# Will this change to a Trainium2 kernel pass its check?

The kernel runs 3 model parts in a row (internlm, longf, tinymoe) on the 8 cores of one Trainium2 chip. It is written with Tile and Bass and kept as a source tree under src/, which a build step joins into one file. The check builds it, runs it in the instruction-level simulator with the race detector on, and compares the outputs with a reference. The source before the change passes.

## The change

~~~diff
--- a/src/common/stream.py
+++ b/src/common/stream.py
@@ -8,7 +8,7 @@
     src: Any
     queue: str = "sync"
 class Stream:
-    def __init__(self, tc, marks, ring=12, soft=6):
+    def __init__(self, tc, marks, ring=12, soft=5):
         self.tc, self.nc, self.marks, self.count = tc, tc.nc, marks, 0
         self.hard = cycle([tc.alloc_semaphore(f"stream_{n}") for n in range(ring)])
         self.soft = cycle([tc.alloc_semaphore(f"soft_{n}") for n in range(soft)])
--- a/src/internlm/attention.py
+++ b/src/internlm/attention.py
@@ -4,7 +4,6 @@
 from src.common.types import BF16, F32, P
 from src.internlm.config import HEAD, QUERIES, SCALE, TILES
 BANK_TILES = 4
-LATER = (TILES - 1,)
 def score(k, plan, i, g):
     ring = k.pairs if i < BANK_TILES else k.wide
     out = ring.take("score", [P, i + 1, P], F32)
@@ -14,32 +13,30 @@
         k.nc.tensor.matmul(out[:, first:last, :], lhsT=query, rhs=keys[:, first:last, :], start=True, stop=last <= i)
     chain(k.nc, out[:, i, :], [(k.consts.ident[:], k.consts.upto[:])], start=False)
     return out
-def score_heads(k, plan, i):
-    plan.scores[i] = [score(k, plan, i, g)[:].rearrange("t j r -> t (j r)") for g in range(QUERIES)]
 def begin_weights(k, plan, i):
+    scores = [score(k, plan, i, g)[:].rearrange("t j r -> t (j r)") for g in range(QUERIES)]
     tiles = plan.weighted[i] = [plan.weights.take() for _ in range(QUERIES)]
     flat = [t[:].rearrange("t j r -> t (j r)")[:, : (i + 1) * P] for t in tiles]
     plan.scored[i] = flat, plan.small.take()[:]
-    exponents(k.nc, flat, plan.scores[i], SCALE, plan.scored[i][1])
+    exponents(k.nc, flat, scores, SCALE, plan.scored[i][1])
 def end_weights(k, plan, i):
     normalize(k.nc, *plan.scored[i])
 def weigh(k, plan, i):
-    score_heads(k, plan, i)
     begin_weights(k, plan, i)
     end_weights(k, plan, i)
-def flip_weights(k, plan, i, engines=("dve", "act")):
+def flip_weights(k, plan, i):
     count = i + 1
     turned = plan.weightsT.take()
-    for g, engine in enumerate(engines):
-        bank = (k.flips if i in LATER else k.turns).take("turn", [P, count, P], BF16)
+    turns = k.pairs if count == TILES else k.turns
+    for g, engine in enumerate(("dve", "act")):
+        bank = turns.take("turn", [P, count, P], BF16)
         flip(k.nc, bank, [plan.weighted[i][g][:, j, :] for j in range(count)], k.consts.ident)
         copy(k.nc, engine, turned[:, :count, g, :], bank[:])
     plan.weighted[i] = turned
-def mix_values(k, plan, i):
-    out = (k.sums if i in LATER else k.mixes).take("mix", [HEAD, QUERIES, P], F32)
+def mix_values(k, link, plan, i):
+    out = (k.sums if i == TILES - 1 else k.mixes).take("mix", [HEAD, QUERIES, P], F32)
     chain(k.nc, out[:], [(plan.v[:, j, :], plan.weighted[i][:, j]) for j in range(i + 1)])
-    plan.mixed[i] = plan.mix.take()
-    copy(k.nc, "act", plan.mixed[i][:], out[:])
-def gather_heads(link, plan, i):
-    link.gather(plan.mix_all[i][:], plan.mixed[i][:], "R e g t -> S e R g t")
+    mix = plan.mix.take()
+    copy(k.nc, "act", mix[:], out[:])
+    link.gather(plan.mix_all[i][:], mix[:], "R e g t -> S e R g t")
 
--- a/src/internlm/loads.py
+++ b/src/internlm/loads.py
@@ -2,10 +2,10 @@
 from src.common.types import P
 from src.internlm.config import ANGLE_PARTS, CHUNKS, QUERIES, STEPS, TILES, WEIGHTS
 from src.internlm.tokens import far_columns, near_columns
-def projection_loads(k, plan, c, weights):
+def projection_loads(k, plan, c):
     size = STEPS // CHUNKS
-    for w in weights:
-        tile, src = plan.w[c][w], k.ins[f"internlm_{WEIGHTS[w][0]}"][:, :].rearrange("(p s) n -> p s n", s=STEPS)
+    for (name, _), tile in zip(WEIGHTS, plan.w[c]):
+        src = k.ins[f"internlm_{name}"][:, :].rearrange("(p s) n -> p s n", s=STEPS)
         yield Load(tile, tile[:], src[:, c * size : (c + 1) * size, :])
 def angle_loads(k, plan, part):
     rows = slice(ANGLE_PARTS[part][0] * P, (ANGLE_PARTS[part][-1] + 1) * P)
@@ -15,13 +15,11 @@
     x = [Load(plan.x[i], plan.x[i][:], k.ins["internlm_x"][i * P : (i + 1) * P, :]) for i in range(TILES)]
     yield Load(plan.gain_row, plan.gain_row[:], k.ins["internlm_g_a"][:].unsqueeze(0), "scalar")
     yield x[0]
-    yield from projection_loads(k, plan, 0, (1, 2))
+    yield from projection_loads(k, plan, 0)
     yield x[1]
-    yield from projection_loads(k, plan, 1, (1, 2))
     yield from angle_loads(k, plan, 0)
+    yield from projection_loads(k, plan, 1)
     yield x[2]
-    yield from projection_loads(k, plan, 0, (0,))
-    yield from projection_loads(k, plan, 1, (0,))
     yield from angle_loads(k, plan, 1)
     yield from x[3:]
 def output_loads(k, plan, core):
--- a/src/internlm/plan.py
+++ b/src/internlm/plan.py
@@ -7,11 +7,12 @@
         a = k.arena
         tiles = range(TILES)
         self.x = [a.sbuf("x", [P, WIDTH], BF16, C + 4096 * i, "load-attn1") for i in tiles]
-        s, self.w = k.area(C + 20_480, C + 36_864), [[None] * len(WEIGHTS) for _ in range(CHUNKS)]
-        for w in (1, 2, 0):
-            for c in range(CHUNKS):
-                name, width = WEIGHTS[w]
-                self.w[c][w] = s.take(name, [P, STEPS // CHUNKS, width], BF16, "load-attn1")
+        size, at, self.w = STEPS // CHUNKS, C + 20_480, []
+        for c in range(CHUNKS):
+            self.w.append([])
+            for name, width in WEIGHTS:
+                self.w[c].append(a.sbuf(name, [P, size, width], BF16, at, "load-attn1"))
+                at += size * width * 2
         self.xT = Ring(a, "xT", [P, STEPS, P], BF16, D, 2, "attn1")
         self.mix_all = [a.sbuf("mix_all", [P, CORES, QUERIES, P], BF16, GATHERED + 4096 * i, "load-proj1") for i in tiles]
         s = k.area(D + 28_672, D + 36_864)
@@ -45,8 +46,7 @@
         self.weightsT = s.ring("weightsT", [P, TILES, QUERIES, P], BF16, 1, "attn1")
         self.small = s.ring("small", [P, 4, QUERIES], F32, 4, "attn1")
         self.mix = s.ring("mix", [P, QUERIES, P], BF16, 3, "attn1")
-        self.scaled, self.flipped, self.projected, self.raws, self.heads = {}, {}, {}, {}, {}
-        self.scores, self.scored, self.weighted, self.mixed = {}, {}, {}, {}
+        self.scaled, self.flipped, self.projected, self.heads, self.scored, self.weighted = {}, {}, {}, {}, {}, {}
     def angles_of(self, i):
         part = next(n for n, tiles in enumerate(ANGLE_PARTS) if i in tiles)
         return [t[:, i - ANGLE_PARTS[part][0], :] for t in self.angles[part]]
--- a/src/internlm/qkv.py
+++ b/src/internlm/qkv.py
@@ -1,44 +1,37 @@
 from src.common.evac import copy, scaled
 from src.common.pe import flip
 from src.common.types import ALU, BF16, F32, P
-from src.internlm.config import CHUNKS, HEAD, QKV, STEPS, TURNED, WEIGHTS
-SIZE = STEPS // CHUNKS
-def spot(weight):
-    at = sum(width for _, width in WEIGHTS[:weight])
-    return slice(at, at + WEIGHTS[weight][1])
-def open_bank(k, plan, i):
-    plan.projected[i] = k.heads.take("qkv", [P, QKV], F32)
-def project(k, plan, i, chunk, weights, start, stop):
-    out, xT = plan.projected[i], plan.flipped[i]
-    for n in range(SIZE):
-        for w in weights:
-            first, last = (n, w) == (0, weights[0]), (n, w) == (SIZE - 1, weights[-1])
-            rhs = plan.w[chunk][w][:, n, :]
-            lhsT = xT[:, chunk * SIZE + n, :]
-            k.nc.tensor.matmul(out[:, spot(w)], lhsT=lhsT, rhs=rhs, start=start and first, stop=stop and last, skip_group_check=True)
-def scale_heads(k, plan, i, heads=range(TURNED)):
-    some, root, qkv = slice(heads[0], heads[-1] + 1), plan.root[:, i : i + 1], plan.projected[i]
-    raw = plan.raws[i] = plan.raw.take()
-    wide = qkv[:, heads[0] * HEAD : (heads[-1] + 1) * HEAD]
-    scaled(k.nc, "act", raw[:, some].rearrange("t h e -> t (h e)"), wide, root)
-    if heads[-1] == TURNED - 1:
-        scaled(k.nc, "act", plan.v[:, i, :], qkv[:, TURNED * HEAD :], root)
-def turn_heads(k, plan, i, heads=range(TURNED)):
-    nc, count, some = k.nc, len(heads), slice(heads[0], heads[-1] + 1)
-    raw, part, qk = plan.raws[i], plan.part.take(), plan.qk.take()
-    views = (raw[:, some], part[:, 0, some], part[:, 1, some], qk[:, some])
-    pairs, straight, crossed, out = (t.rearrange("t h (two e) -> t h two e", two=2) for t in views)
+from src.internlm.config import CHUNKS, HEAD, QKV, STEPS, TURNED
+def project(k, plan, i, steps):
+    if steps[0] == 0:
+        plan.projected[i] = k.heads.take("qkv", [P, QKV], F32)
+    out, xT, size = plan.projected[i], plan.flipped[i], STEPS // CHUNKS
+    for s in steps:
+        at = 0
+        for tile in plan.w[s // size]:
+            width = tile.shape[-1]
+            start, stop = (s, at) == (0, 0), s == STEPS - 1 and at + width == QKV
+            rhs = tile[:, s % size, :]
+            k.nc.tensor.matmul(out[:, at : at + width], lhsT=xT[:, s, :], rhs=rhs, start=start, stop=stop, skip_group_check=True)
+            at += width
+def turn_heads(k, plan, i):
+    nc = k.nc
+    root, qkv = plan.root[:, i : i + 1], plan.projected[i]
+    raw, part, qk = plan.raw.take(), plan.part.take(), plan.qk.take()
+    scaled(nc, "act", raw[:].rearrange("t h e -> t (h e)"), qkv[:, 0 : TURNED * HEAD], root)
+    scaled(nc, "act", plan.v[:, i, :], qkv[:, TURNED * HEAD :], root)
+    pairs, straight, crossed, out = (t.rearrange("t h (two e) -> t h two e", two=2) for t in (raw[:], part[:, 0], part[:, 1], qk[:]))
     cos, sin = plan.angles_of(i)
-    cos = cos.unsqueeze(1).unsqueeze(1).to_broadcast([P, count, 2, HEAD // 2])
-    sin = sin.unsqueeze(1).to_broadcast([P, count, HEAD // 2])
+    cos = cos.unsqueeze(1).unsqueeze(1).to_broadcast([P, TURNED, 2, HEAD // 2])
+    sin = sin.unsqueeze(1).to_broadcast([P, TURNED, HEAD // 2])
     nc.vector.tensor_tensor(straight, pairs, cos, ALU.mult)
     for half in range(2):
         nc.vector.tensor_tensor(crossed[:, :, half, :], pairs[:, :, 1 - half, :], sin, ALU.mult)
     for half, op in enumerate((ALU.subtract, ALU.add)):
         nc.vector.tensor_tensor(out[:, :, half, :], straight[:, :, half, :], crossed[:, :, half, :], op)
     plan.heads[i] = qk
-def flip_heads(k, plan, i, heads=range(TURNED)):
-    bank = k.flips.take("flip", [P, len(heads), P], BF16)
-    flip(k.nc, bank, [plan.heads[i][:, h, :] for h in heads], k.consts.ident)
-    copy(k.nc, "dve", plan.qkT[:, i, heads[0] : heads[-1] + 1], bank[:])
+def flip_heads(k, plan, i):
+    bank = k.flips.take("flip", [P, TURNED, P], BF16)
+    flip(k.nc, bank, [plan.heads[i][:, h, :] for h in range(TURNED)], k.consts.ident)
+    copy(k.nc, "dve", plan.qkT[:, i], bank[:])
 
--- a/src/internlm/tokens.py
+++ b/src/internlm/tokens.py
@@ -19,8 +19,9 @@
     plan.scaled[i] = plan.xg.take()
     k.nc.vector.tensor_tensor(plan.scaled[i][:], plan.x[i][:], plan.gain[:], ALU.mult)
 def statistics(k, plan, i, core):
-    mean_square(k.nc, plan.mean_square[:, i : i + 1], plan.x[i][:], WIDTH, plan.junk.take()[:])
-    inverse_root(k.nc, plan.root[:, i : i + 1], plan.mean_square[:, i : i + 1], EPS, k.consts.half[:])
+    one = slice(i, i + 1)
+    mean_square(k.nc, plan.mean_square[:, one], plan.x[i][:], WIDTH, plan.junk.take()[:])
+    inverse_root(k.nc, plan.root[:, one], plan.mean_square[:, one], EPS, k.consts.half[:])
     k.nc.gpsimd.tensor_copy(plan.x_near[:, i, :], plan.x[i][:, near_columns(core)])
     k.nc.gpsimd.tensor_copy(plan.x_far[:, i, :], plan.x[i][:, far_columns(core)])
 def flip_tokens(k, plan, i):
--- a/src/schedule.py
+++ b/src/schedule.py
@@ -9,6 +9,7 @@
 from src.internlm import output as output1
 from src.internlm import qkv as qkv1
 from src.internlm import tokens as tokens1
+from src.internlm.config import STEPS as STEPS1
 from src.internlm.config import TILES as TILES1
 from src.internlm.plan import Plan as Plan1
 from src.longf import attention as attention2
@@ -24,6 +25,7 @@
 from src.tinymoe import tokens as tokens3
 from src.tinymoe.pipeline import Pipeline
 from src.tinymoe.plan import Plan as Plan3
+QUARTER = STEPS1 // 4
 LATER_SENDS = 13
 class Schedule:
     def __init__(self, k):
@@ -47,29 +49,20 @@
         self.connect([t[:] for t in self.one.mix_all[:-1] + [self.one.y_near[i] for i in (1, 2, 3)]], 2 * TILES1 - 3, spare=LATER_SENDS)
     def internlm(self):
         k, p = self.k, self.one
-        def kv(i, c):
-            if c == 0:
-                qkv1.open_bank(k, p, i)
-            qkv1.project(k, p, i, c, (1, 2), c == 0, False)
-        def q(i, c):
-            qkv1.project(k, p, i, c, (0,), False, c == 1)
         return {
             "load_w_o": lambda: self.load(loads1.output_loads(k, p, self.pool_core)),
             "stats": lambda i: tokens1.statistics(k, p, i, self.pool_core),
             "flip": lambda i: tokens1.flip_tokens(k, p, i),
             "spread_gain": lambda: tokens1.spread_gain(k, p),
             "scale": lambda i: tokens1.scale_tokens(k, p, i),
-            "kv": kv,
-            "q": q,
-            "raise_heads": lambda i: qkv1.scale_heads(k, p, i),
+            "project": lambda i, q: qkv1.project(k, p, i, range(q * QUARTER, (q + 1) * QUARTER)),
             "turn": lambda i: qkv1.turn_heads(k, p, i),
             "flip_heads": lambda i: qkv1.flip_heads(k, p, i),
             "weigh": lambda i: attention1.weigh(k, p, i),
             "begin_weights": lambda i: attention1.begin_weights(k, p, i),
             "end_weights": lambda i: attention1.end_weights(k, p, i),
-            "flip_weights": lambda i, *engines: attention1.flip_weights(k, p, i, engines or ("dve", "act")),
-            "score": lambda i: attention1.score_heads(k, p, i),
-            "mix": lambda i: (attention1.mix_values(k, p, i), attention1.gather_heads(self.link, p, i)),
+            "flip_weights": lambda i: attention1.flip_weights(k, p, i),
+            "mix": lambda i: attention1.mix_values(k, self.link, p, i),
             "near_out": lambda i: output1.project_near(k, self.link, p, i),
             "far_out": lambda i: output1.project_far(k, p, i),
             "send_far": lambda: output1.send_far(self.link, p),
--- a/src/score.py
+++ b/src/score.py
@@ -10,11 +10,8 @@
 spread_gain = step("spread_gain")
 scale = step("scale")
 load_w_o = step("load_w_o")
-kv = step("kv")
-q = step("q")
-raise_heads = step("raise_heads")
+project = step("project")
 turn = step("turn")
-score = step("score")
 flip_heads = step("flip_heads")
 weigh = step("weigh")
 flip_weights = step("flip_weights")
@@ -66,13 +63,14 @@
 load_lower = step("load_lower")
 INTERNLM = (
     spread_gain(), wake(20), scale(0), flip(0), stats(0), load_biases(), load_rows(),
-    kv(0, 0), scale(1), flip(1), stats(1), kv(0, 1), scale(2), kv(1, 0), kv(1, 1), flip(2), q(0, 0), q(0, 1), raise_heads(0), turn(0),
-    load_w_o(), stats(2), load_heads(), q(1, 0), scale(3), flip_heads(0), weigh(0), q(1, 1), raise_heads(1), turn(1), stats(3),
-    kv(2, 0), kv(2, 1), flip_heads(1), flip_weights(0), flip(3), weigh(1), mix(0), q(2, 0), scale(4), q(2, 1), raise_heads(2), turn(2),
-    stats(4), late_consts(),
-    kv(3, 0), flip_heads(2), flip_weights(1), kv(3, 1), mix(1), weigh(2), flip(4), q(3, 0), q(3, 1), raise_heads(3), turn(3),
-    flip_weights(2), kv(4, 0), flip_heads(3), mix(2), weigh(3), kv(4, 1), q(4, 0), q(4, 1), flip_weights(3), raise_heads(4), turn(4), mix(3),
-    near_out(1), flip_heads(4), score(4), begin_weights(4), near_out(2), end_weights(4), near_out(3),
+    project(0, 0), project(0, 1), scale(1), flip(1), stats(1), scale(2), project(0, 2), project(0, 3), turn(0), load_w_o(), stats(2),
+    load_heads(), project(1, 0), project(1, 1), flip(2), project(1, 2), scale(3), flip_heads(0), weigh(0), project(1, 3),
+    turn(1), stats(3),
+    project(2, 0), project(2, 1), flip_heads(1), flip_weights(0), flip(3), weigh(1), mix(0), project(2, 2), scale(4),
+    project(2, 3), turn(2), stats(4), late_consts(),
+    project(3, 0), flip_heads(2), flip_weights(1), project(3, 1), mix(1), weigh(2), flip(4), project(3, 2), project(3, 3),
+    turn(3), flip_weights(2), project(4, 0), flip_heads(3), mix(2), weigh(3), project(4, 1), project(4, 2), project(4, 3),
+    flip_weights(3), turn(4), mix(3), near_out(1), flip_heads(4), begin_weights(4), near_out(2), end_weights(4), near_out(3),
 )
 CROSSING = (
     links(0), near_consts(), flip2(0), project2(0), flip2(1), flip_heads2(0), project2(1), flip2(2), mark(1),
~~~

## Review

The change shrinks the soft semaphore ring in src/common/stream.py from 6 to 5, reorders the loads and the placement of the projection weights, and merges the projection steps. Which files make up the source tree around these modules?

~~~text
$ wc -l src/*
    1 src/NAME
  206 src/build.py
   64 src/common/arena.py
   41 src/common/consts.py
   11 src/common/evac.py
   25 src/common/exchange.py
   30 src/common/first.py
   13 src/common/memory.py
   41 src/common/norms.py
   11 src/common/order.py
   15 src/common/pe.py
   29 src/common/program.py
    7 src/common/rows.py
   15 src/common/softmax.py
   23 src/common/stream.py
   11 src/common/types.py
   44 src/internlm/attention.py
   17 src/internlm/config.py
   30 src/internlm/loads.py
   46 src/internlm/output.py
   52 src/internlm/plan.py
   43 src/internlm/qkv.py
   32 src/internlm/tokens.py
   63 src/longf/attention.py
   23 src/longf/config.py
   34 src/longf/loads.py
   81 src/longf/near.py
   85 src/longf/own.py
   19 src/longf/params.py
   62 src/longf/plan.py
   14 src/longf/qkv.py
   11 src/longf/tokens.py
   11 src/main.py
  189 src/schedule.py
   97 src/score.py
   10 src/tinymoe/config.py
   33 src/tinymoe/experts.py
   18 src/tinymoe/loads.py
   25 src/tinymoe/output.py
   37 src/tinymoe/pipeline.py
   43 src/tinymoe/plan.py
   49 src/tinymoe/tokens.py
 1711 total
~~~

The list shows 1711 lines, with src/common/stream.py of 23 lines and src/common/arena.py of 64 lines. The soft ring of semaphores is the smallest edit and may be the most dangerous. How does Stream use the soft semaphores, and which loads take one?

~~~text
$ cat -n src/common/stream.py | sed -n '1,23p'
1	from dataclasses import dataclass
2	from itertools import cycle, groupby
3	from typing import Any
4	@dataclass(frozen=True)
5	class Load:
6	    tile: Any
7	    out: Any
8	    src: Any
9	    queue: str = "sync"
10	class Stream:
11	    def __init__(self, tc, marks, ring=12, soft=6):
12	        self.tc, self.nc, self.marks, self.count = tc, tc.nc, marks, 0
13	        self.hard = cycle([tc.alloc_semaphore(f"stream_{n}") for n in range(ring)])
14	        self.soft = cycle([tc.alloc_semaphore(f"soft_{n}") for n in range(soft)])
15	    def load(self, loads, mark=None):
16	        for _, group in groupby(loads, key=lambda load: id(load.tile)):
17	            group = [(next(self.soft if load.queue == "gpsimd" else self.hard), load) for load in group]
18	            self.count += 1
19	            with self.tc.tile_critical(name=f"load_{self.count}", done={(sem, 16): [load.tile] for sem, load in group}):
20	                if mark is not None:
21	                    self.marks.hold(getattr(self.nc, group[0][1].queue), mark)
22	                for sem, load in group:
23	                    getattr(self.nc, load.queue).dma_start(out=load.out, in_=load.src).then_inc(sem, 16)
~~~

Stream shows that gpsimd loads draw from the soft ring (line 17) and that each load adds 16 to its semaphore with a done entry (lines 19 and 23). The changed flip_weights(4) moves from the flips ring to the pairs ring. Hazards now named: a soft semaphore reused early, a PSUM bank shared. Where are the PSUM rings placed and who makes them?

~~~text
$ cat -n src/common/program.py | sed -n '1,29p'
1	from src.common.arena import END, SMALL, Area, Arena, Banks
2	from src.common.consts import Consts
3	from src.common.order import Marks
4	from src.common.stream import Stream
5	CONSTANTS_END = SMALL + 1312
6	class Program:
7	    def __init__(self, tc, ins, outs, stack):
8	        self.tc, self.nc, self.ins, self.outs = tc, tc.nc, ins, outs
9	        self.arena = Arena(tc, stack)
10	        self.consts = Consts(self.nc, Area(self.arena, SMALL, CONSTANTS_END))
11	        self.marks = Marks(tc)
12	        self.stream = Stream(tc, self.marks)
13	        self.flips = Banks(self.arena, [0, 1])
14	        self.spread = Banks(self.arena, [2, 3, 4, 5])
15	        self.pairs = Banks(self.arena, [2, 3])
16	        self.wide = Banks(self.arena, [2, 3, 4, 5], width=2)
17	        self.turns = Banks(self.arena, [5, 4])
18	        self.mixes = Banks(self.arena, [5])
19	        self.heads = Banks(self.arena, [6, 7])
20	        self.outputs = Banks(self.arena, [7])
21	        self.far = Banks(self.arena, [6, 7])
22	        self.near = Banks(self.arena, [2, 3])
23	        self.scores = Banks(self.arena, [4, 5, 0, 1, 4, 5, 4, 5, 4, 5])
24	        self.sums = Banks(self.arena, [6, 7])
25	        self.lifts = Banks(self.arena, [2, 3, 4, 5])
26	        self.lone = Banks(self.arena, [0])
27	        self.own = Banks(self.arena, [0, 4, 5])
28	    def area(self, start=CONSTANTS_END, end=END):
29	        return Area(self.arena, start, end)
~~~

The soft ring is drawn by loads with queue gpsimd, by src/common/stream.py line 17. Which lines of src/ name that queue or build a Load, so that the loads on the soft ring can be counted in order?

~~~text
$ grep -rnE 'gpsimd|Load\(|stream\.load|loads[123]\.' src
src/tinymoe/tokens.py:35:    nc.gpsimd.tensor_tensor(plan.scale[:], plan.scale[:], k.consts.half[:TOKENS, :], ALU.pow)
src/tinymoe/loads.py:5:    yield Load(plan.gates, plan.gates[:], k.ins["tinymoe_gates"][:, :])
src/tinymoe/loads.py:6:    yield Load(plan.gain_raw, plan.gain_raw[:], k.ins["tinymoe_g_m"][:].rearrange("(s p b) -> p s b", p=P, b=2), "gpsimd")
src/tinymoe/loads.py:11:        yield Load(tile, out[:, rows, :], src[:, rows, :])
src/schedule.py:43:        self.k.stream.load(loads, self.mark)
src/schedule.py:45:        self.load(loads1.first_loads(self.k, self.one))
src/schedule.py:46:        self.core, self.pool_core = self.k.nc.sync.partition_id(), self.k.nc.gpsimd.partition_id()
src/schedule.py:57:            "load_w_o": lambda: self.load(loads1.output_loads(k, p, self.pool_core)),
src/schedule.py:118:            "mark_sent": lambda n: k.marks.pass_by(k.nc.gpsimd, n),
src/schedule.py:130:            "load_heads": lambda: self.load(loads2.head_loads(k, p, self.pool_core)),
src/schedule.py:131:            "load_biases": lambda: self.load(loads2.bias_loads(k, p, self.core)),
src/schedule.py:132:            "load_rows": lambda: self.load(loads2.row_loads(k, p)),
src/schedule.py:133:            "load_own": lambda: loads2.load_own_rows(k, p, self.one),
src/schedule.py:169:            "load_small": lambda: self.load(loads3.small_loads(k, p)),
src/schedule.py:170:            "load_lift": lambda x, *which: self.load(loads3.lift_loads(k, p, x, which or (0, 1))),
src/schedule.py:171:            "load_lower": lambda x: self.load(loads3.lower_loads(k, p, x)),
src/internlm/tokens.py:24:    k.nc.gpsimd.tensor_copy(plan.x_near[:, i, :], plan.x[i][:, near_columns(core)])
src/internlm/tokens.py:25:    k.nc.gpsimd.tensor_copy(plan.x_far[:, i, :], plan.x[i][:, far_columns(core)])
src/internlm/loads.py:9:        yield Load(tile, tile[:], src[:, c * size : (c + 1) * size, :])
src/internlm/loads.py:13:        yield Load(tile, tile[:], k.ins[f"internlm_{name}"][rows, :].rearrange("(i p) e -> p i e", p=P))
src/internlm/loads.py:15:    x = [Load(plan.x[i], plan.x[i][:], k.ins["internlm_x"][i * P : (i + 1) * P, :]) for i in range(TILES)]
src/internlm/loads.py:16:    yield Load(plan.gain_row, plan.gain_row[:], k.ins["internlm_g_a"][:].unsqueeze(0), "scalar")
src/internlm/loads.py:30:        yield Load(tile, tile[:], src, "gpsimd")
src/common/stream.py:17:            group = [(next(self.soft if load.queue == "gpsimd" else self.hard), load) for load in group]
src/common/order.py:11:            self.hold(self.tc.nc.gpsimd, n)
src/common/consts.py:7:    nc.gpsimd.affine_select(
src/common/consts.py:20:        nc.gpsimd.memset(self.ident[:], 1.0)
src/common/consts.py:22:        nc.gpsimd.memset(self.owned[:], 0.0)
src/common/consts.py:24:        nc.gpsimd.memset(self.upto[:], 0.0)
src/common/consts.py:26:        nc.gpsimd.memset(self.half[:], -0.5)
src/common/consts.py:27:        nc.gpsimd.memset(self.eighth[:], 1.0 / CORES)
src/common/consts.py:30:        self.nc.gpsimd.memset(self.one[:], 1.0)
src/common/consts.py:31:        self.nc.gpsimd.memset(self.since[:], 0.0)
src/common/norms.py:5:    nc.gpsimd.tensor_scalar_add(out, value, eps)
src/common/norms.py:6:    nc.gpsimd.tensor_tensor(out, out, half, ALU.pow)
src/common/norms.py:14:    nc.gpsimd.tensor_tensor(root, safe, half, ALU.pow)
src/common/norms.py:34:    nc.gpsimd.tensor_tensor(root, var, half, ALU.pow)
src/longf/near.py:14:        nc.gpsimd.memset(pick[:], 1.0)
src/longf/near.py:16:    nc.gpsimd.memset(plan.near_mask[:], 0.0)
src/longf/loads.py:14:        yield Load(plan.w_qkv, plan.w_qkv[:, :, columns], by_step(k.ins[f"longf_w_{name}"][:, mine]), "gpsimd")
(45 lines in all)
~~~

The grep named gpsimd queue loads in src/internlm/loads.py line 30, src/longf/loads.py line 14 and src/tinymoe/loads.py line 6; it listed 40 of 45 lines, so the longf file has more to show. How many loads of the first layer go through the soft ring at load_w_o?

~~~text
$ cat -n src/internlm/loads.py | sed -n '1,30p'
1	from src.common.stream import Load
2	from src.common.types import P
3	from src.internlm.config import ANGLE_PARTS, CHUNKS, QUERIES, STEPS, TILES, WEIGHTS
4	from src.internlm.tokens import far_columns, near_columns
5	def projection_loads(k, plan, c, weights):
6	    size = STEPS // CHUNKS
7	    for w in weights:
8	        tile, src = plan.w[c][w], k.ins[f"internlm_{WEIGHTS[w][0]}"][:, :].rearrange("(p s) n -> p s n", s=STEPS)
9	        yield Load(tile, tile[:], src[:, c * size : (c + 1) * size, :])
10	def angle_loads(k, plan, part):
11	    rows = slice(ANGLE_PARTS[part][0] * P, (ANGLE_PARTS[part][-1] + 1) * P)
12	    for name, tile in zip(("cos", "sin"), plan.angles[part]):
13	        yield Load(tile, tile[:], k.ins[f"internlm_{name}"][rows, :].rearrange("(i p) e -> p i e", p=P))
14	def first_loads(k, plan):
15	    x = [Load(plan.x[i], plan.x[i][:], k.ins["internlm_x"][i * P : (i + 1) * P, :]) for i in range(TILES)]
16	    yield Load(plan.gain_row, plan.gain_row[:], k.ins["internlm_g_a"][:].unsqueeze(0), "scalar")
17	    yield x[0]
18	    yield from projection_loads(k, plan, 0, (1, 2))
19	    yield x[1]
20	    yield from projection_loads(k, plan, 1, (1, 2))
21	    yield from angle_loads(k, plan, 0)
22	    yield x[2]
23	    yield from projection_loads(k, plan, 0, (0,))
24	    yield from projection_loads(k, plan, 1, (0,))
25	    yield from angle_loads(k, plan, 1)
26	    yield from x[3:]
27	def output_loads(k, plan, core):
28	    for tile, columns in ((plan.w_near, near_columns(core)), (plan.w_far, far_columns(core))):
29	        src = k.ins["internlm_w_o"][:, columns].rearrange("(r g p) n -> p r g n", g=QUERIES, p=P)
30	        yield Load(tile, tile[:], src, "gpsimd")
~~~

The listing stopped at line 14 of src/longf/loads.py, at the limit of 40 lines. Which loads there use the gpsimd queue, how many semaphores does each group take, and on which tile do they land?

~~~text
$ cat -n src/longf/loads.py | sed -n '1,34p'
1	import concourse.bass as bass
2	from src.common.first import arms
3	from src.common.stream import Load
4	from src.common.types import ENGINE, P
5	from src.longf.config import HALF, HEAD, HEADS, NORMS, OWN, ROW_DOWN, ROW_NORMS, ROW_O, ROW_QKV, ROWS_A_TILE, TILES, WORKERS
6	from src.longf.tokens import rows_of
7	HEAD_COLUMNS = HEADS * HEAD
8	def by_step(src):
9	    return src.rearrange("(s p) n -> p s n", p=P)
10	def head_loads(k, plan, core):
11	    mine = bass.ds((core % WORKERS) * HEAD_COLUMNS, HEAD_COLUMNS)
12	    for n, name in enumerate("qkv"):
13	        columns = slice(n * HEAD_COLUMNS, (n + 1) * HEAD_COLUMNS)
14	        yield Load(plan.w_qkv, plan.w_qkv[:, :, columns], by_step(k.ins[f"longf_w_{name}"][:, mine]), "gpsimd")
15	def bias_loads(k, plan, core):
16	    k.nc.gpsimd.memset(plan.rows[ROW_QKV : ROW_QKV + 1, 3 * HEAD_COLUMNS :], 0.0)
17	    mine = bass.ds((core % WORKERS) * HEAD_COLUMNS, HEAD_COLUMNS)
18	    for n, name in enumerate("qkv"):
19	        columns = slice(n * HEAD_COLUMNS, (n + 1) * HEAD_COLUMNS)
20	        yield Load(plan.rows, plan.rows[ROW_QKV : ROW_QKV + 1, columns], k.ins[f"longf_b_{name}"][mine].unsqueeze(0))
21	    for row, name in ((ROW_O, "b_o"), (ROW_DOWN, "b_down"), *((ROW_NORMS + n, name) for n, name in enumerate(NORMS))):
22	        yield Load(plan.rows, plan.rows[row : row + 1, :], k.ins[f"longf_{name}"][:].unsqueeze(0))
23	    yield Load(plan.b_up, plan.b_up[:], k.ins["longf_b_up"][:].rearrange("(s p) -> s p", p=P))
24	def row_loads(k, plan):
25	    for name in ("w_o", "w_up", "w_down"):
26	        tile = getattr(plan, name)
27	        yield Load(tile, tile[:], by_step(k.ins[f"longf_{name}"][:, :]))
28	def load_own_rows(k, plan, before):
29	    for rank, _ in arms(k.tc, ENGINE.SP):
30	        for j in range(TILES):
31	            rows = rows_of(before, j)[rank * ROWS_A_TILE : (rank + 1) * ROWS_A_TILE, :]
32	            for h in range(2):
33	                at = h * OWN + j * ROWS_A_TILE
34	                k.nc.sync.dma_start(out=plan.x_own[at : at + ROWS_A_TILE, :], in_=rows[:, h * HALF : (h + 1) * HALF])
~~~

By the diff, the plan puts the projection weights from C + 20480 to C + 36864, and the changed placement starts at the same byte. Which bytes the sizes give depends on the constants STEPS, CHUNKS and WEIGHTS, which src/internlm/loads.py imports from src/internlm/config.py (line 3). What are the values of those constants?

~~~text
$ grep -rnE . src/internlm/config.py
1:TOKENS = 640
2:WIDTH = 2048
3:TILES = TOKENS // 128
4:EPS = 1e-6
5:SCALE = 0.088388348
6:HEAD = 128
7:QUERIES = 2
8:STEPS = WIDTH // 128
9:TURNED = QUERIES + 1
10:QKV = (QUERIES + 2) * HEAD
11:WEIGHTS = (("w_q", QUERIES * HEAD), ("w_k", HEAD), ("w_v", HEAD))
12:CHUNKS = 2
13:ANGLE_PARTS = (range(1), range(1, TILES))
14:READ = 768
15:NEAR_COLUMNS = READ // 8
16:FAR_COLUMNS = (WIDTH - READ) // 8
17:PACK = TILES * FAR_COLUMNS + NEAR_COLUMNS
~~~

Soft ring uses seen: two for w_near and w_far, three in the w_qkv group, one for the gain_raw load, so six against the new five, and gain_raw likely takes soft_0 again. Line 19 of src/common/stream.py passes a done argument to tile_critical; how Tile counts a semaphore that two loads share has not been read yet. Which pages of the docs speak of the done argument, a software descriptor queue or a reused semaphore?

~~~text
$ grep -rnE 'done=|reus.*semaphore|semaphore.*reus|SWDGE|software DGE|tile_critical' docs
(library or docs, not printed)
~~~

The diff's INTERNLM steps show load_w_o and load_heads before the crossing, but load_small was not shown. Where does load_small come, and what follows flip_weights(4)?

~~~text
$ cat -n src/score.py | sed -n '77,97p'
77	CROSSING = (
78	    links(0), near_consts(), flip2(0), project2(0), flip2(1), flip_heads2(0), project2(1), flip2(2), mark(1),
79	    load_lift(0, 0, after=1), flip_heads2(1), project2(2), flip_weights(4), flip_heads2(2),
80	)
81	LONGF = (
82	    near_attend(0), mix(4), near_attend(1), near(0), warm(2), near_attend(2), near_attend(3),
83	    flip_rows(), weigh2(0), mark(2), load_small(), load_lift(0, 1, after=2), load_lift(1, after=2), near_out(4),
84	    near(1), far_out(3), near(2), far_out(2), near(3), near(4), near(5), near(6),
85	    weigh2(1), merge_gains(), flip2(3), project2(3),
86	    near(7), near(8), mark_sent(3), load_lower(0, after=3), load_lift(2), flip_heads2(3), far_out(4), far_out(0), near_out(0), load_own(),
87	)
88	TINYMOE = (
89	    flip3(), keep3(), far_out(1), links(1), flip_weights2(0), mix2(0), weigh2(2), flip_weights2(1), lift(0, 0), mix2(1), lift(0, 1),
90	    flip_weights2(2),
91	    weigh2(3), mix2(2), lift(0, 2), lift(0, 3), flip_weights2(3), mix2(3), own(0), load_lower(1), load_lift(3),
92	    load_lower(2), lift(1, 0), scales(), send_far(), lift(1, 1), lift(1, 2), factors(), gate(0), lift(1, 3), gate(1), near(9),
93	    spread_norm(0), spread_norm(1), lower(0), lift(2, 0), lift(2, 1), own(1), lift(2, 2), lift(2, 3), own(2), mark_sent(6),
94	    load_lift(4, after=6), load_lower(3), load_lower(4), gate(2), lower(1), expert(3), own_lift(0), own_lift(1), own_lift(2),
95	    own_lower(0), own_lower(1), own(3), own_lower(2), own_lower(3), own(4),
96	    store_near(1, 2, 3, 4), store_far(), expert(4), lower(4), finish(0), own(5), own(6), finish(1), finish(2),
97	)
~~~

The diff and the score show the soft loads at load_w_o, load_heads and load_small, in this order, so by lines 14 and 17 of src/common/stream.py, with the ring cut to five, gain_raw takes the semaphore that w_near took. The docs index points to programming-models/02-tile.md and its sections on critical sections. What does that page say about done and a semaphore used again?

~~~text
$ grep -rnE 'done|already (waited|used)|same semaphore|reuse' docs/trainium-docs/programming-models/02-tile.md
(library or docs, not printed)
~~~

The grep pointed to lines 118 to 172 of 02-tile.md, where values count from the section entry and sections may share a semaphore. What order do those lines require between two sections on one semaphore, above all for DMAs in flight?

~~~text
$ cat -n docs/trainium-docs/programming-models/02-tile.md | sed -n '128,176p'
(library or docs, not printed)
~~~

Lines 149 to 157 of 02-tile.md say that, with done=, an increment on a listed semaphore waits for the count of the section before it (line 174 excepts increments from other cores), which closes the soft reuse as a race. Which steps take PSUM from k.pairs, k.near, k.spread, k.wide, k.lifts or another ring on banks 2 and 3?

~~~text
$ grep -rnE 'k\.(pairs|near|spread|wide|lifts|flips|turns|mixes|sums|heads|outputs|far|scores|lone|own)\b|psum\(' src
src/tinymoe/tokens.py:19:        bank = k.flips.take("flip", [P, SOURCE_STEPS // 2, TOKENS], BF16)
src/tinymoe/tokens.py:32:    total = k.sums.take("squares", [TOKENS, 1], F32)
src/tinymoe/tokens.py:43:    root = k.sums.take("root", [P, TOKENS], F32)
src/tinymoe/tokens.py:46:    factor = k.sums.take("factor", [P, EXPERTS, TOKENS], F32)
src/tinymoe/experts.py:6:    return [k.lifts.take("lift", [P, HIDDEN_STEPS, TOKENS], F32) for _ in range(count)]
src/tinymoe/experts.py:33:    return [k.arena.psum("down3", [TOKENS, BANK_COLUMNS], F32, bank) for bank in (1, 6, 7)][: WIDTH // BANK_COLUMNS]
src/tinymoe/output.py:11:    plan.totals = [k.arena.psum("total3", [OWN, BANK_COLUMNS], F32, bank) for bank in (1, 6, 7)]
src/schedule.py:121:            "wake": lambda n: keep_warm(k.nc, k.flips.take("warm", [P, P], F32)[:], k.consts.ident[:], n),
src/schedule.py:122:            "warm": lambda n, bank=0: keep_warm(k.nc, k.arena.psum("warm", [P, 512], F32, bank)[:], p.w_o[:, 0, 0:512], 2 * n),
src/internlm/tokens.py:15:        columns, bank = slice(n * size, (n + 1) * size), k.spread.take("gain", [P, size], F32)
src/internlm/tokens.py:30:        bank = k.flips.take("flip", [P, HALF, P], BF16)
src/internlm/output.py:16:    out = project_columns(k, k.outputs, plan, i, plan.w_near, plan.x_near[:, i, :])
src/internlm/output.py:24:    out = project_columns(k, k.far, plan, i, plan.w_far, plan.x_far[:, i, :])
src/internlm/attention.py:9:    ring = k.pairs if i < BANK_TILES else k.wide
src/internlm/attention.py:34:        bank = (k.flips if i in LATER else k.turns).take("turn", [P, count, P], BF16)
src/internlm/attention.py:39:    out = (k.sums if i in LATER else k.mixes).take("mix", [HEAD, QUERIES, P], F32)
src/internlm/qkv.py:10:    plan.projected[i] = k.heads.take("qkv", [P, QKV], F32)
src/internlm/qkv.py:41:    bank = k.flips.take("flip", [P, len(heads), P], BF16)
src/common/arena.py:33:    def psum(self, name, shape, dtype, bank):
src/common/arena.py:55:        return self.arena.psum(name, shape, dtype, bank)
src/longf/params.py:8:    bank = k.flips.take("flip", [P, BLOCKS, 8], BF16)
src/longf/tokens.py:9:    bank = k.flips.take("flip", [P, STEPS, P], BF16)
src/longf/near.py:21:    return [k.near.take(name, [count, HALF], F32) for _ in range(2)]
src/longf/near.py:41:        bank = k.flips.take("flip", [P, STEPS // 2, NEAR], BF16)
src/longf/near.py:48:    bank = k.sums.take("near_hidden", [P, HIDDEN_STEPS, NEAR], F32)
src/longf/own.py:25:    out = k.lone.take("out2", [P, HALF], F32)
src/longf/own.py:34:    bank = k.lone.take("flip", [P, BLOCKS, P], BF16)
src/longf/own.py:42:    out = k.sums.take("spread", [P, HALF], F32)
src/longf/own.py:48:    bank = k.own.take("hidden2", [P, TOKENS], F32)
src/longf/own.py:54:    bank = k.own.take("down2", [P, HALF], F32)
src/longf/own.py:64:    bank = k.lone.take("rows", [P, HALF], F32)
src/longf/attention.py:23:    out = k.scores.take("score2", [group.count, width], F32)
src/longf/attention.py:44:        bank = k.flips.take("flip", [P, len(group.keys), group.count], BF16)
src/longf/attention.py:51:    sums = k.sums.take("mix2", [P, group.count], F32)
src/longf/qkv.py:7:    out = k.sums.take("qkv2", [P, QKV], F32)
src/longf/qkv.py:12:    bank = k.flips.take("flip", [P, 2, P], BF16)
~~~

The grep showed banks 2 and 3 taken by pairs, wide, spread, near and lifts. How tiles at one offset are ordered stays open. The other hazards are closed by the lines read, or are weighed as open. Does the changed kernel pass the check?

## Verdict

1. The change cuts the soft ring to five, reorders weights and loads, merges the projections, and moves flip_weights(4) to pairs.
2. Soft ring: w_near and w_far take one semaphore each, w_qkv three, so gain_raw (src/tinymoe/loads.py line 6) becomes the sixth use and shares soft_0 with w_near. Tile counts a semaphore listed in done= from section entry, and holds back an increment, unless it comes from another core, while the section before it still has part of its count to add (02-tile.md lines 147, 157 and 174). That wait is for w_near to land, whose load is earlier, so it closes the race. This risk weighs most.
3. Weights: STEPS is 16, CHUNKS 2, so each chunk holds 8 x 512 x 2 = 8192 bytes and two end at C + 36864, the old bound.
4. Banks 2 and 3: the complete grep of rings shows pairs, wide, spread, near and lifts there. Between begin_weights(4) and flip_weights(4) the CROSSING steps use sums and flips; near(0) follows mix(4). Exponents read the scores before the turn.
5. Rings weightsT and xT are read before their slots return in the new INTERNLM order.
6. Open: the ordering of PSUM tiles at one offset was not read; likely Tile orders them by bytes. Mangling in src/build.py was not read.

Forecast: passes.

## The check

~~~text
tile_stack_internlm_longf_tinymoe.py: 40 modules, 1526 lines
Relative error of output 0 in the simulator: 3.708e-03
Relative error of output 1 in the simulator: 6.815e-03
Relative error of output 2 in the simulator: 7.846e-03
1 passed
~~~

## What the pass rests on

The run passed with relative errors of 3.708e-03, 6.815e-03 and 7.846e-03. In the changed projection one start opens the bank for q, k and v over all four quarters of steps, a choice that can be taken away alone. What are the exact lines of project in the changed source?

~~~text
$ cat -n src/internlm/qkv.py | sed -n '1,37p'
1	from src.common.evac import copy, scaled
2	from src.common.pe import flip
3	from src.common.types import ALU, BF16, F32, P
4	from src.internlm.config import CHUNKS, HEAD, QKV, STEPS, TURNED
5	def project(k, plan, i, steps):
6	    if steps[0] == 0:
7	        plan.projected[i] = k.heads.take("qkv", [P, QKV], F32)
8	    out, xT, size = plan.projected[i], plan.flipped[i], STEPS // CHUNKS
9	    for s in steps:
10	        at = 0
11	        for tile in plan.w[s // size]:
12	            width = tile.shape[-1]
13	            start, stop = (s, at) == (0, 0), s == STEPS - 1 and at + width == QKV
14	            rhs = tile[:, s % size, :]
15	            k.nc.tensor.matmul(out[:, at : at + width], lhsT=xT[:, s, :], rhs=rhs, start=start, stop=stop, skip_group_check=True)
16	            at += width
17	def turn_heads(k, plan, i):
18	    nc = k.nc
19	    root, qkv = plan.root[:, i : i + 1], plan.projected[i]
20	    raw, part, qk = plan.raw.take(), plan.part.take(), plan.qk.take()
21	    scaled(nc, "act", raw[:].rearrange("t h e -> t (h e)"), qkv[:, 0 : TURNED * HEAD], root)
22	    scaled(nc, "act", plan.v[:, i, :], qkv[:, TURNED * HEAD :], root)
23	    pairs, straight, crossed, out = (t.rearrange("t h (two e) -> t h two e", two=2) for t in (raw[:], part[:, 0], part[:, 1], qk[:]))
24	    cos, sin = plan.angles_of(i)
25	    cos = cos.unsqueeze(1).unsqueeze(1).to_broadcast([P, TURNED, 2, HEAD // 2])
26	    sin = sin.unsqueeze(1).to_broadcast([P, TURNED, HEAD // 2])
27	    nc.vector.tensor_tensor(straight, pairs, cos, ALU.mult)
28	    for half in range(2):
29	        nc.vector.tensor_tensor(crossed[:, :, half, :], pairs[:, :, 1 - half, :], sin, ALU.mult)
30	    for half, op in enumerate((ALU.subtract, ALU.add)):
31	        nc.vector.tensor_tensor(out[:, :, half, :], straight[:, :, half, :], crossed[:, :, half, :], op)
32	    plan.heads[i] = qk
33	def flip_heads(k, plan, i):
34	    bank = k.flips.take("flip", [P, TURNED, P], BF16)
35	    flip(k.nc, bank, [plan.heads[i][:, h, :] for h in range(TURNED)], k.consts.ident)
36	    copy(k.nc, "dve", plan.qkT[:, i], bank[:])
~~~

Does a start in the middle of an accumulation raise an error when skip_group_check is set, or does it only give other numbers?

~~~text
$ cat -n docs/trainium-docs/memories/02-psum.md | sed -n '154,175p'
(library or docs, not printed)
~~~

The size of an error that counts as a failure has not been seen. Does the output of the last check or its listing name a tolerance next to the relative errors?

~~~text
$ grep -rnE '[Tt]oleran|[Rr]elative|assert|limit' check.log
(not printed)
~~~

Lines 156, 166 and 173 of 02-psum.md say that a second start clears the bank's written bits on the 32-partition quadrants that its output touches, and that, with the group check skipped, a group still adding in that bank and quadrant overwrites its partial sum at its next matmul without start, so that its numbers go wrong without an error message (lines 168, 170 and 171 list other cases, in which the simulator raises). The output of the check above named no tolerance. Does the check catch a second start at the head of the second weight chunk?

The merged project in src/internlm/qkv.py adds 16 steps of q, k and v into one PSUM bank, which line 13 opens with one start, at step 0 and column 0. That single start guards the partial sums. With a start at each chunk, step 8 clears the written bits of the whole bank, so q, k and v overwrite the sums of steps 0 to 7. Each projection then keeps the sums of steps 8 to 15 alone, and the output of the first model should be wrong by far more than rounding.

~~~diff
--- a/src/internlm/qkv.py
+++ b/src/internlm/qkv.py
@@ -10,7 +10,7 @@
         at = 0
         for tile in plan.w[s // size]:
             width = tile.shape[-1]
-            start, stop = (s, at) == (0, 0), s == STEPS - 1 and at + width == QKV
+            start, stop = (s % size, at) == (0, 0), s == STEPS - 1 and at + width == QKV
             rhs = tile[:, s % size, :]
             k.nc.tensor.matmul(out[:, at : at + width], lhsT=xT[:, s, :], rhs=rhs, start=start, stop=stop, skip_group_check=True)
             at += width
~~~

Wrong values: the build and the run should finish without a race, a deadlock or a raised error, and the comparison should fail on output 0 with an error far above 3.708e-03.

~~~text
tile_stack_internlm_longf_tinymoe.py: 40 modules, 1526 lines
Relative error of output 0 in the simulator: 4.153e-01
Relative error of output 1 in the simulator: 4.580e-01
Relative error of output 2 in the simulator: 5.446e-01
E   AssertionError: relative error 4.153468e-01 > 2e-2 in output 0
E   assert 0.415346798646123 < 0.02
1 failed
~~~

## Why

In src/internlm/qkv.py the changed project sums q, k and v over 16 steps in one "qkv" tile of k.heads; line 13 sets start once per token tile, on the q matmul of step 0. With line 13 alone altered, so that start came again at step 8, output 0 had relative error 4.153e-01 against a limit of 2e-2; the changed kernel had 3.708e-03. That bears out the single start, and the error fits the forecast that the sums of steps 0 to 7 are overwritten. No run isolates the soft ring of five, the new loads and placement, or flip_weights(4) on k.pairs.

In these runs, the three projections sharing a bank held with start set once per token tile, on its first matmul, and failed with start set again halfway through the sum.

Read before the verdict: src/common/stream.py:1-23, src/common/program.py:1-29, src/internlm/loads.py:1-30, src/longf/loads.py:1-34, src/score.py:77-97, docs/trainium-docs/programming-models/02-tile.md:128-176.
